# Will this change to a Trainium2 kernel pass its check?

The kernel runs 3 model parts in a row (fnetl, yuan, dsdec) on the 8 cores of one Trainium2 chip. It is written with Tile and Bass and kept as a source tree under src/, which a build step joins into one file. The check builds it, runs it in the instruction-level simulator with the race detector on, and compares the outputs with a reference. The source before the change passes.

## The change

~~~diff
--- a/src/common/layout.py
+++ b/src/common/layout.py
@@ -1,19 +1,11 @@
 from src.common.stream import Load
-NAMES = {"": "yuan", "3": "dsdec"}
-EARLY = 3
 def cols(block):
     return slice(128 * block, 128 * block + 128)
-def load(kit, place, name, pieces=1, columns=slice(None)):
+def load(kit, place, name, pieces=1):
     a, src = kit.arena[place], kit.ins[name]
     blocks = src.shape[0] // 128
-    whole, step = src[:, columns].rearrange("(k p) f -> p k f", k=blocks), blocks // pieces
+    whole, step = src[:, :].rearrange("(k p) f -> p k f", k=blocks), blocks // pieces
     return [Load(place, a, a[:, i : i + step, :], whole[:, i : i + step, :]) for i in range(0, blocks, step)]
-def gate_up_loads(kit, layer, early, pieces):
-    columns, half = (slice(0, 128 * EARLY), "A") if early else (slice(128 * EARLY, None), "B")
-    gate = load(kit, f"WG{half}{layer}", f"{NAMES[layer]}_w_gate", pieces, columns)
-    up = load(kit, f"WU{half}{layer}", f"{NAMES[layer]}_w_up", pieces, columns)
-    return [one for pair in zip(gate, up) for one in pair]
-def gate_up(kit, layer, which, k, first, count):
-    half, start = ("A", 0) if first < 128 * EARLY else ("B", 128 * EARLY)
-    return kit.arena[f"{which}{half}{layer}"][:, k, first - start : first - start + count]
+def paired(first, second):
+    return [one for pair in zip(first, second) for one in pair]
 
--- a/src/common/plan.py
+++ b/src/common/plan.py
@@ -60,17 +60,15 @@
     "X1B1": ("W2", 4480, (128, 4, 80), bf),
     "VB": ("W7", 0, (128, 8, 80), bf),
     "Y0T": ("W8", 0, (128, 8, 80), bf),
-    "Y0G": ("B", 8192, (80, 8, 1024), bf),
+    "Y0G": ("C", 0, (80, 8, 1024), bf),
     "SUM0": ("H", 2048, (128, 8, 320), bf),
     "SUM1": ("H", 7168, (128, 8, 320), bf),
     "OUT0": ("OUT", 0, (128, 8, 320), bf),
     "OUT1": ("OUT", 5120, (128, 8, 320), bf),
     "IN0": ("IN", 0, (128, 8, 320), bf),
     "IN1": ("IN", 5120, (128, 8, 320), bf),
-    "WGA": ("A", 0, (128, 16, 384), bf),
-    "WUA": ("A", 12288, (128, 16, 384), bf),
-    "WGB": ("A", 24576, (128, 16, 304), bf),
-    "WUB": ("A", 34304, (128, 16, 304), bf),
+    "WG": ("A", 0, (128, 16, 688), bf),
+    "WU": ("A", 22016, (128, 16, 688), bf),
     "WQ": ("B", 0, (128, 16, 256), bf),
     "WK": ("B", 8192, (128, 16, 256), bf),
     "WV": ("B", 16384, (128, 16, 256), bf),
@@ -105,10 +103,8 @@
     "XM": ("W11", 0, (128, 16, 24), bf),
     "P240": ("W7", 0, (128, 8, 24), bf),
     "P241": ("W7", 384, (128, 8, 24), bf),
-    "WGA3": ("A", 0, (128, 16, 384), bf),
-    "WUA3": ("A", 12288, (128, 16, 384), bf),
-    "WGB3": ("A", 24576, (128, 16, 300), bf),
-    "WUB3": ("A", 34304, (128, 16, 300), bf),
+    "WG3": ("A", 0, (128, 16, 684), bf),
+    "WU3": ("A", 21888, (128, 16, 684), bf),
     "LATT0": ("B", 0, (128, 4, 1024), bf),
     "LATT1": ("B", 8192, (128, 4, 1024), bf),
     "LATT2": ("B", 16384, (128, 4, 1024), bf),
--- a/src/dsdec/loads.py
+++ b/src/dsdec/loads.py
@@ -20,7 +20,7 @@
     out.append(Load("GCR", a["GCR"], a["GCR"][:, :], ins["dsdec_g_c"][:].unsqueeze(0).to_broadcast([3, 512])))
     src = ins["dsdec_w_o"]
     out += [Load("WO3", a["WO3"], a["WO3"][:, h, :], src[128 * h : 128 * h + 128, :]) for h in range(2)]
-    out += layout.gate_up_loads(kit, "3", True, 2) + layout.gate_up_loads(kit, "3", False, 2)
+    out += layout.paired(layout.load(kit, "WG3", "dsdec_w_gate", 4), layout.load(kit, "WU3", "dsdec_w_up", 4))
     wd, src = a["WDN"], ins["dsdec_w_down"]
     out += [Load("WD3", wd, wd[:, k, :], src[128 * k : 128 * k + 128, :]) for k in range(5)]
     return out + [Load("WD3", wd, wd[: HID - 640, 5, :], src[640:HID, :])]
--- a/src/dsdec/stage_cache.py
+++ b/src/dsdec/stage_cache.py
@@ -3,7 +3,8 @@
 from src.common.layout import cols
 from src.dsdec.config import KC, MINE, TILES
 ALU, BF = mybir.AluOpType, mybir.dt.bfloat16
-def turn_tiles(kit, banks, jobs):
+FED_AFTER = 4
+def turn_tiles(kit, banks, jobs, feed=None):
     nc, a, pe = kit.nc, kit.arena, kit.pe
     left = []
     for n, (dst, tiles, rows) in enumerate(jobs):
@@ -17,11 +18,13 @@
         line, engine = (kit.dve, nc.vector) if n % 2 else (kit.act, nc.scalar)
         copy = nc.vector.tensor_copy if n % 2 else nc.scalar.copy
         pe.hold(engine, pe.tick(ins))
+        if feed and n == FED_AFTER:
+            kit.stream.feed(feed, after=(pe, pe.n))
         left.append((line, line.tick(copy(dst, out))))
 def turn_first(kit):
     a, pe, act, dve = kit.arena, kit.pe, kit.act, kit.dve
     with kit.section("dsdec_turn") as s:
-        turn_tiles(kit, range(7), sequence_jobs(kit, 0))
+        turn_tiles(kit, range(7), sequence_jobs(kit, 0), feed=24.6)
         s.last()
         s.ends(pe, *a.get("LAT0", "ROT0", "CB"))
         s.ends(act, *a.get("LATT0", "ROTT0"))
@@ -30,7 +33,6 @@
 def run(kit):
     nc, a, pe, act, dve = kit.nc, kit.arena, kit.pe, kit.act, kit.dve
     with kit.section("dsdec_prepare") as s:
-        kit.stream.feed(12.3, after=(kit.pool, kit.pool.tick(nc.gpsimd.nop())))
         nc.vector.memset(a["QP"][:], 0.0)
         turn = nc.vector.tensor_scalar_mul(a["M3"][:64, 64:128], a["CB"][:64, TURN_D : TURN_D + 64], a["TURN3"][:64, 1:2])
         dve.tick(turn)
@@ -38,7 +40,7 @@
         m3, cos = a["M3"][:64, 0:64], a["TURN3"][:64, 0:1]
         dve.tick(nc.vector.scalar_tensor_tensor(m3, a["CB"][:64, IDENT : IDENT + 64], cos, a["M3"][:64, 64:128], ALU.mult, ALU.add))
         jobs = [(a["WUKT"][:, h, :], [a["WUK"][:, k, 128 * h : 128 * h + 128] for k in range(KC)], 128) for h in range(2)]
-        turn_tiles(kit, range(8), sum((sequence_jobs(kit, b) for b in range(1, MINE)), jobs))
+        turn_tiles(kit, range(8), sum((sequence_jobs(kit, b) for b in range(1, MINE)), jobs), feed=10.8)
         s.last()
         s.ends(pe, *a.get("WUK", "LAT1", "ROT1", "LAT2", "ROT2", "CB"))
         s.ends(act, *a.get("WUKT", "LATT1", "ROTT1", "LATT2", "ROTT2"))
--- a/src/dsdec/stage_ffn.py
+++ b/src/dsdec/stage_ffn.py
@@ -1,6 +1,6 @@
 from concourse import mybir
 from src.common import norm
-from src.common.layout import cols, gate_up
+from src.common.layout import cols
 from src.dsdec import small_norm
 from src.dsdec.config import B, FT, KD
 ACTF, MULT = mybir.ActivationFunctionType, mybir.AluOpType.mult
@@ -21,11 +21,10 @@
         tail, full = FT[5][1], []
         for m, (first, count) in enumerate(FT):
             at = 64 if count == tail else 0
-            outs = (gates[m // 3][:count, m % 3, :], "WG"), (ups[m // 3][at : at + count, m % 3, :], "WU")
+            outs = (gates[m // 3][:count, m % 3, :], "WG3"), (ups[m // 3][at : at + count, m % 3, :], "WU3")
             for k in range(KD):
-                for out, which in outs:
-                    w = gate_up(kit, "3", which, k, first, count)
-                    ins = nc.tensor.matmul(out, w, a["H3T"][:, k, :], start=k == 0, stop=k == KD - 1)
+                for out, name in outs:
+                    ins = nc.tensor.matmul(out, a[name][:, k, first : first + count], a["H3T"][:, k, :], start=k == 0, stop=k == KD - 1)
             if m == 0:
                 known, rate = small_norm.rate(kit, x4, a.bank(5, B))
                 nc.scalar.preload_act_table(ACTF.Silu)
@@ -60,7 +59,7 @@
             line.tick(copy(a[f"FS{part}"][:], out))
             s.ends(line, a[f"FS{part}"])
         s.last()
-        s.ends(pe, *a.get("X3T", "GO", "CB", "SQ3", "ONES_B", "WGA3", "WUA3", "WGB3", "WUB3", "HID3", "WDN"))
+        s.ends(pe, *a.get("X3T", "GO", "CB", "SQ3", "ONES_B", "WG3", "WU3", "HID3", "WDN"))
         s.ends(act, *a.get("SQ3", "LNR", "EPS", "SG3", "GT3"))
         s.ends(dve, *a.get("X4", "H3T", "LNR", "VECB", "SG3", "GT3", "HID3"))
         s.ends_all(pe, act, dve)
--- a/src/fnetl/stage_norm.py
+++ b/src/fnetl/stage_norm.py
@@ -9,7 +9,6 @@
         residual = [a["X1R"][:, 4 * h : 4 * h + 4, :].rearrange("p m t -> p (m t)") for h in range(2)]
         for part in range(2):
             fold.start(kit, part, residual[part])
-        kit.warm(s, 3, 3.6)
         full = [fold.receive(kit, s, part, part) for part in range(2)]
         sums = [a.bank(6, 80), a.bank(7, 80)]
         count, rate = norm.centered(kit, full, [a.bank(0, 320), a.bank(1, 320)], sums, vec(kit, "fnetl_g_b0"))
--- a/src/schedule.py
+++ b/src/schedule.py
@@ -43,16 +43,17 @@
 def yuan(kit):
     nc, a, exchange, send = kit.nc, kit.arena, kit.exchange, kit.exchange.send
     send(gather(flat(a["ZR"]), a["GZ"][:]), gather(a["LNZ"][:, 40:80], a["RATEZ"][:]))
-    stage_attention.run(kit)
+    with exchange.over(a["Y0G"], rooted=True):
+        stage_attention.run(kit)
+        send(to_root(a["Y0R"][:80, :], a["Y0G"][:], lambda r: a["Y0G"][:, r, :]))
     with exchange.over(*a.get("SUM0", "SUM1", "IN0", "IN1", "RATE")):
         scatter_parts(kit)
         yuan_norm.run(kit)
         exchange.start(*halves(kit, "H2T"), gather(a["LNR"][:, 80:120], a["RATE"][:]))
         stage_cache.turn_first(kit)
         exchange.arrive(block=True)
+    store(kit, kit.outs[0][:, :], a["Y0G"][:], nc.gpsimd)
     yuan_ffn.run(kit)
-    send(to_root(a["Y0R"][:80, :], a["Y0G"][:], lambda r: a["Y0G"][:, r, :]))
-    store(kit, kit.outs[0][:, :], a["Y0G"][:], nc.gpsimd)
     last_rows = [gather(flat(a[f"P24{part}"]), a[f"GX{part}"][:]) for part in range(2)]
     rows = [scatter(a[f"OUT{part}"][:], a[f"IN{part}"][:]) for part in range(2)]
     send(*(x for pair in zip(last_rows, rows) for x in pair))
--- a/src/yuan/attend.py
+++ b/src/yuan/attend.py
@@ -128,7 +128,8 @@
     turned = heads[1].turned_leave(full, dve, nc.vector)
     pe.hold(nc.scalar, mixed)
     act.hold(nc.tensor, act.tick(nc.scalar.copy(a["MIX"][:, 0, :], a.bank(MIXED[0], T))))
-    kit.stream.hold(nc.tensor, "WO")
+    pe.hold(nc.gpsimd, mixed)
+    kit.pool.tick(nc.gpsimd.nop())
     for m in range(AHEAD // 2):
         output(0, m)
     dve.hold(nc.tensor, turned)
--- a/src/yuan/loads.py
+++ b/src/yuan/loads.py
@@ -13,7 +13,8 @@
     for place, name in (("WK", "yuan_w_k"), ("WQ", "yuan_w_q"), ("WV", "yuan_w_v")):
         out += layout.load(kit, place, name)
     out += angles(kit) + layout.load(kit, "WO", "yuan_w_o")
-    out += layout.gate_up_loads(kit, "", True, 2) + dsdec_loads.sequence(kit, 0) + layout.gate_up_loads(kit, "", False, 2)
+    out += layout.paired(layout.load(kit, "WG", "yuan_w_gate", 4), layout.load(kit, "WU", "yuan_w_up", 4))
+    out += dsdec_loads.sequence(kit, 0)
     wd, src = kit.arena["WDN"], kit.ins["yuan_w_down"]
     out += [Load("WDN", wd, wd[:, k, :], src[128 * k : 128 * k + 128, :]) for k in range(5)]
     return out + [Load("WDN", wd, wd[at : at + HID - 640, 5, :], src[640:HID, :]) for at in (0, 64)]
--- a/src/yuan/prepare.py
+++ b/src/yuan/prepare.py
@@ -22,6 +22,8 @@
 def turn_angles(kit, banks):
     nc, a, pe, dve = kit.nc, kit.arena, kit.pe, kit.dve
     with kit.section("yuan_angles") as s:
+        kit.warm(s, 7, 3.6)
+        kit.stream.feed(19, after=(pe, pe.n))
         turned = []
         for c, bank in enumerate(banks):
             out = a.bank(bank, 320)
--- a/src/yuan/stage_ffn.py
+++ b/src/yuan/stage_ffn.py
@@ -1,6 +1,6 @@
 from concourse import mybir
 from src.common import evacuate, norm
-from src.common.layout import EARLY, cols, gate_up
+from src.common.layout import cols
 from src.yuan.config import FT, KD, LATE, ROWS, T
 SILU, MULT = mybir.ActivationFunctionType.Silu, mybir.AluOpType.mult
 BANKS = ((0, 1), (2, 3), (4, 5), (6, 7))
@@ -17,21 +17,19 @@
         def products(m, part):
             first, count = FT[m]
             for k in range(KD // 2):
-                for out, which in zip(outputs(m), ("WG", "WU")):
+                for out, name in zip(outputs(m), ("WG", "WU")):
                     ins = nc.tensor.matmul(
-                        out, gate_up(kit, "", which, KD // 2 * part + k, first, count), parts[part][:, :, k, :],
+                        out, a[name][:, KD // 2 * part + k, first : first + count], parts[part][:, :, k, :],
                         start=part == 0 and k == 0, stop=part == 1 and k == KD // 2 - 1,
                     )
             return ins
-        kit.stream.feed(until="WO3", after=(kit.pool, kit.pool.tick(nc.gpsimd.nop())))
-        for m in range(EARLY):
-            products(m, 0)
+        for m in range(4):
+            ins = products(m, 0)
+            if m == 0:
+                kit.stream.feed(until="WO3", after=(pe, pe.tick(ins)))
         for m, (first, count) in enumerate(FT):
             if m >= 4:
                 dve.hold(nc.tensor, made[m - 4])
-            if m == EARLY:
-                kit.stream.hold(nc.tensor, "WGB", "WUB")
-            if m >= EARLY:
                 products(m, 0)
             full = pe.tick(products(m, 1))
             (gate, up), scaled, gated = outputs(m), a["GT"][:count, m % 2], a["SG"][:count, m % 2, :]
@@ -47,7 +45,8 @@
             made.append(dve.tick(nc.vector.tensor_tensor(a["HID"][:count, m, :], gated, scaled[:, 1, :], MULT)))
         s.ends(act, a["GT"])
         s.ends(dve, *a.get("GT", "RATE"))
-        s.ends(pe, *a.get("IN0", "IN1", "WGA", "WUA", "WGB", "WUB"))
+        s.ends(pe, *a.get("IN0", "IN1", "WG", "WU"))
+        kit.stream.feed(10.8, after=(pe, full))
         nc.scalar.preload_act_table_set(norm.TABLES)
         def product(blocks, outs):
             for m, out in zip(blocks, outs):
~~~

## Review

The diff moves Y0G to region C, sends it earlier, drops two stream holds, and merges the gate and up weights. What does the memory plan place in regions A, B and C, and which tiles share the bytes of Y0G?

~~~text
$ cat -n src/common/plan.py | sed -n '1,80p'
1	from concourse import mybir
2	bf, f32 = mybir.dt.bfloat16, mybir.dt.float32
3	REGIONS = {
4	    "K": 7552,
5	    "A": 44032,
6	    "B": 32768,
7	    "C": 24576,
8	    "D": 16384,
9	    "F": 27648,
10	    "H": 12288,
11	    "OUT": 10240,
12	    "IN": 10240,
13	    "W1": 2560,
14	    "W2": 6144,
15	    "W6": 4864,
16	    "W7": 1280,
17	    "W8": 1280,
18	    "W9": 1664,
19	    "W11": 4096,
20	    "W12": 768,
21	    "W13": 2304,
22	}
23	PLACES = {
24	    "CB": ("K", 0, (128, 640), bf),
25	    "ONES_B": ("K", 1280, (128, 128), bf),
26	    "IDF": ("K", 1536, (128, 128), f32),
27	    "VECB": ("K", 2048, (128, 108), bf),
28	    "YGA": ("K", 2272, (128, 16), f32),
29	    "EPS": ("K", 2336, (128, 1), f32),
30	    "TURN3": ("K", 2368, (128, 2), bf),
31	    "COS2": ("K", 2400, (128, 320), bf),
32	    "SIN2": ("K", 3040, (128, 320), bf),
33	    "M3": ("K", 3680, (128, 128), bf),
34	    "STAT": ("K", 4064, (128, 64), f32),
35	    "LNR": ("K", 4320, (128, 160), f32),
36	    "GCR": ("K", 4960, (3, 512), bf),
37	    "QP": ("K", 5984, (128, 5, 3, 32), bf),
38	    "MASK": ("K", 7488, (128, 1), f32),
39	    "ZERO": ("K", 6976, (128, 256), bf),
40	    "X": ("A", 0, (128, 5, 1024), bf),
41	    "CD": ("A", 10240, (128, 8, 1024), bf),
42	    "SD": ("A", 26624, (128, 8, 1024), bf),
43	    "CT": ("C", 0, (128, 2, 640), bf),
44	    "X1R": ("C", 0, (128, 8, 80), f32),
45	    "CTT": ("C", 2560, (128, 5, 160), bf),
46	    "PT": ("C", 4160, (128, 8, 2, 80), bf),
47	    "XO": ("C", 6720, (128, 1024), bf),
48	    "TABF": ("C", 8768, (128, 512), f32),
49	    "VECR": ("C", 10816, (128, 128), bf),
50	    "CSN": ("C", 11584, (80, 2, 4, 64), bf),
51	    "Y0R": ("W11", 2048, (128, 1024), bf),
52	    "H1": ("C", 15360, (128, 4, 640), bf),
53	    "WU1": ("D", 0, (128, 8, 512), bf),
54	    "WD1": ("D", 8192, (128, 4, 1024), bf),
55	    "FOLD": ("H", 0, (128, 4, 256), bf),
56	    "VS": ("W1", 0, (128, 8, 80), f32),
57	    "CV": ("W2", 0, (128, 8, 80), f32),
58	    "SQ": ("W2", 2560, (128, 8, 80), bf),
59	    "X1B0": ("W2", 3840, (128, 4, 80), bf),
60	    "X1B1": ("W2", 4480, (128, 4, 80), bf),
61	    "VB": ("W7", 0, (128, 8, 80), bf),
62	    "Y0T": ("W8", 0, (128, 8, 80), bf),
63	    "Y0G": ("B", 8192, (80, 8, 1024), bf),
64	    "SUM0": ("H", 2048, (128, 8, 320), bf),
65	    "SUM1": ("H", 7168, (128, 8, 320), bf),
66	    "OUT0": ("OUT", 0, (128, 8, 320), bf),
67	    "OUT1": ("OUT", 5120, (128, 8, 320), bf),
68	    "IN0": ("IN", 0, (128, 8, 320), bf),
69	    "IN1": ("IN", 5120, (128, 8, 320), bf),
70	    "WGA": ("A", 0, (128, 16, 384), bf),
71	    "WUA": ("A", 12288, (128, 16, 384), bf),
72	    "WGB": ("A", 24576, (128, 16, 304), bf),
73	    "WUB": ("A", 34304, (128, 16, 304), bf),
74	    "WQ": ("B", 0, (128, 16, 256), bf),
75	    "WK": ("B", 8192, (128, 16, 256), bf),
76	    "WV": ("B", 16384, (128, 16, 256), bf),
77	    "WO": ("B", 24576, (128, 2, 2048), bf),
78	    "WDN": ("C", 0, (128, 6, 2048), bf),
79	    "ZR": ("W12", 0, (128, 8, 40), bf),
80	    "LNZ": ("K", 4960, (128, 80), f32),
~~~

Y0G would move from B 8192 to C 0, with 8 times 1024 elements, inside WDN at C 0 with 6 times 2048 elements. The memory plan's first half showed the regions but not the streams. Where is the stream class with feed and hold defined and called?

~~~text
$ grep -rnE 'stream\.|class |def feed|def hold' src
src/schedule.py:23:    kit.stream.plan(fnetl_loads.plan(kit), yuan_loads.plan(kit), dsdec_loads.plan(kit))
src/schedule.py:27:    assert not kit.stream.pending, kit.stream.pending[0].key
src/common/section.py:1:class Section:
src/common/section.py:10:        self.kit.stream.enter(self)
src/common/kit.py:6:class Kit:
src/common/arena.py:5:class Arena:
src/common/lines.py:1:class Line:
src/common/lines.py:10:    def hold(self, engine, count=None):
src/common/stream.py:7:class Stream:
src/common/stream.py:21:    def feed(self, size=None, *, until=None, after=None):
src/common/stream.py:47:    def hold(self, engine, *keys):
src/common/constants.py:42:    kit.stream.aside(engine, loads + extra)
src/common/constants.py:44:    nc, dve, a, hold = kit.nc, kit.dve, kit.arena, kit.stream.hold
src/common/constants.py:53:    kit.stream.hold(nc.tensor, "VECR")
src/common/exchange.py:7:class Part(NamedTuple):
src/common/exchange.py:22:class Exchange:
src/build.py:43:class Module:
src/build.py:112:            self.edit(n.lineno, line.index(n.name.encode(), line.index(b"class " if isinstance(n, ast.ClassDef) else b"def ", n.col_offset) + 4), n.name, self.prefix + n.name)
src/fnetl/stage_rows.py:14:        kit.stream.feed(until="WU1")
src/fnetl/stage_ffn.py:50:    kit.stream.hold(nc.tensor, "WD1")
src/fnetl/stage_ffn.py:86:        kit.stream.feed(until="CSN", after=(pe, 3))
src/fnetl/dft.py:7:    nc, a, pe, act, dve, hold = kit.nc, kit.arena, kit.pe, kit.act, kit.dve, kit.stream.hold
src/dsdec/stage_cache.py:33:        kit.stream.feed(12.3, after=(kit.pool, kit.pool.tick(nc.gpsimd.nop())))
src/yuan/project.py:8:class Projection:
src/yuan/stage_ffn.py:26:        kit.stream.feed(until="WO3", after=(kit.pool, kit.pool.tick(nc.gpsimd.nop())))
src/yuan/stage_ffn.py:33:                kit.stream.hold(nc.tensor, "WGB", "WUB")
src/yuan/stage_ffn.py:73:        kit.stream.hold(nc.tensor, "WDN")
src/yuan/stage_finish.py:11:            kit.stream.feed(until="WD3", after=(kit.pool, sent))
src/yuan/prepare.py:6:class FoldHalves:
src/yuan/prepare.py:15:                kit.stream.hold(nc.scalar, place)
src/yuan/attend.py:11:class Head:
src/yuan/attend.py:79:    kit.stream.feed(until="ROT0", after=(kit.pool, kit.pool.tick(nc.gpsimd.nop())))
src/yuan/attend.py:131:    kit.stream.hold(nc.tensor, "WO")
~~~

The grep placed Stream in src/common/stream.py. How does feed pick loads, and how does hold wait?

~~~text
$ cat -n src/common/stream.py | sed -n '1,80p'
1	from collections import namedtuple
2	RING = 12
3	Load = namedtuple("Load", "key target dst src")
4	Ticket = namedtuple("Ticket", "section sem value")
5	def kilobytes(load):
6	    return load.dst.free_nbytes() / 1024
7	class Stream:
8	    def __init__(self, tc):
9	        self.nc = tc.nc
10	        self.sems = [tc.alloc_semaphore(f"stream_{i}") for i in range(RING)]
11	        self.counts = [0] * RING
12	        self.turn = 0
13	        self.section = None
14	        self.pending, self.tickets = [], {}
15	        self.side, self.side_count = tc.alloc_semaphore("stream_side"), 0
16	    def enter(self, section):
17	        self.section, self.counts, self.side_count = section, [0] * RING, 0
18	    def plan(self, *lists):
19	        for loads in lists:
20	            self.pending += loads
21	    def feed(self, size=None, *, until=None, after=None):
22	        if after:
23	            after[0].hold(self.nc.sync, after[1])
24	        if until:
25	            size = sum(map(kilobytes, self.pending[: 1 + max(i for i, x in enumerate(self.pending) if x.key == until)]))
26	        while self.pending and size >= kilobytes(self.pending[0]) - 0.01:
27	            load = self.pending.pop(0)
28	            size -= kilobytes(load)
29	            self.start(load)
30	    def aside(self, engine, loads):
31	        for load in loads:
32	            engine.dma_start(load.dst, load.src).then_inc(self.side, 16)
33	        self.side_count += 16 * len(loads)
34	        for load in loads:
35	            self.section.at(self.side, self.side_count, (load.target,))
36	            self.tickets[load.key] = [Ticket(self.section, self.side, self.side_count)]
37	    def start(self, load):
38	        engine = self.nc.sync
39	        i = self.turn % RING
40	        self.turn += 1
41	        if self.counts[i]:
42	            engine.wait_ge(self.sems[i], self.counts[i])
43	        engine.dma_start(load.dst, load.src).then_inc(self.sems[i], 16)
44	        self.counts[i] += 16
45	        self.section.at(self.sems[i], self.counts[i], (load.target,))
46	        self.tickets.setdefault(load.key, []).append(Ticket(self.section, self.sems[i], self.counts[i]))
47	    def hold(self, engine, *keys):
48	        for ticket in (t for key in keys for t in self.tickets[key]):
49	            if ticket.section is self.section:
50	                engine.wait_ge(ticket.sem, ticket.value)
~~~

The stream has a ring of 12 semaphores and one more for aside, with counts that restart per section, and a feed with after= makes nc.sync wait for a line count. The diff moves the send and the store of Y0G in src/schedule.py. What is the order of sections, sends and stores there before the change?

~~~text
$ cat -n src/schedule.py | sed -n '1,80p'
1	from concourse import mybir
2	from src.common.exchange import gather, scatter, scatter_rows, scatter_tokens, to_root
3	from src.common.kit import Kit
4	from src.dsdec import config as dsdec_config
5	from src.dsdec import loads as dsdec_loads
6	from src.dsdec import stage_attend, stage_cache, stage_enter, stage_out, stage_queries
7	from src.dsdec import stage_ffn as dsdec_ffn
8	from src.dsdec import stage_finish as dsdec_finish
9	from src.fnetl import config as fnetl_config
10	from src.fnetl import loads as fnetl_loads
11	from src.fnetl import stage_ffn, stage_norm, stage_rows
12	from src.yuan import config as yuan_config
13	from src.yuan import loads as yuan_loads
14	from src.yuan import prepare, stage_attention, stage_finish
15	from src.yuan import stage_ffn as yuan_ffn
16	from src.yuan import stage_norm as yuan_norm
17	def spec():
18	    return {**fnetl_config.SPEC, **yuan_config.SPEC, **dsdec_config.SPEC}
19	def flat(t):
20	    return t[:].rearrange("p m t -> p (m t)")
21	def run(tc, ins, outs):
22	    kit = Kit(tc, ins, outs)
23	    kit.stream.plan(fnetl_loads.plan(kit), yuan_loads.plan(kit), dsdec_loads.plan(kit))
24	    fnetl(kit)
25	    yuan(kit)
26	    dsdec(kit)
27	    assert not kit.stream.pending, kit.stream.pending[0].key
28	def halves(kit, name):
29	    return (gather(flat(kit.arena[f"{name}{part}"]), kit.arena[f"IN{part}"][:]) for part in range(2))
30	def scatter_parts(kit):
31	    kit.exchange.send(*(scatter(kit.arena[f"OUT{part}"][:], kit.arena[f"SUM{part}"][:]) for part in range(2)))
32	def store(kit, out, rows, engine):
33	    out = out.rearrange("(r p) f -> p r f", r=8)
34	    for _ in kit.exchange.on_root([engine.engine]):
35	        engine.dma_start(out, rows)
36	def fnetl(kit):
37	    stage_rows.run(kit, kit.nc.scalar.partition_id())
38	    kit.exchange.send(*halves(kit, "X1B"))
39	    stage_ffn.run(kit)
40	    scatter_parts(kit)
41	    prepare.turn_angles(kit, (4, 5))
42	    stage_norm.run(kit)
43	def yuan(kit):
44	    nc, a, exchange, send = kit.nc, kit.arena, kit.exchange, kit.exchange.send
45	    send(gather(flat(a["ZR"]), a["GZ"][:]), gather(a["LNZ"][:, 40:80], a["RATEZ"][:]))
46	    stage_attention.run(kit)
47	    with exchange.over(*a.get("SUM0", "SUM1", "IN0", "IN1", "RATE")):
48	        scatter_parts(kit)
49	        yuan_norm.run(kit)
50	        exchange.start(*halves(kit, "H2T"), gather(a["LNR"][:, 80:120], a["RATE"][:]))
51	        stage_cache.turn_first(kit)
52	        exchange.arrive(block=True)
53	    yuan_ffn.run(kit)
54	    send(to_root(a["Y0R"][:80, :], a["Y0G"][:], lambda r: a["Y0G"][:, r, :]))
55	    store(kit, kit.outs[0][:, :], a["Y0G"][:], nc.gpsimd)
56	    last_rows = [gather(flat(a[f"P24{part}"]), a[f"GX{part}"][:]) for part in range(2)]
57	    rows = [scatter(a[f"OUT{part}"][:], a[f"IN{part}"][:]) for part in range(2)]
58	    send(*(x for pair in zip(last_rows, rows) for x in pair))
59	def dsdec(kit):
60	    nc, a, send = kit.nc, kit.arena, kit.exchange.send
61	    stage_cache.run(kit)
62	    stage_enter.run(kit)
63	    stage_queries.run(kit)
64	    send(scatter_tokens(a["QS"][:], a["GQ"][:]))
65	    stage_finish.run(kit, 0)
66	    rows = [to_root(a[f"Y1R{h}"][:40, :], a[f"Y1G{h}"][:], lambda r, h=h: a[f"Y1G{h}"][:, r, :]) for h in range(2)]
67	    contexts = [scatter_rows(a["CTX"][32 * b : 32 * b + 16, :], a["GC"][8 * b : 8 * b + 8]) for b in range(3)]
68	    with kit.exchange.over(a["Y1G0"], *(part.dst for part in contexts)):
69	        send(rows[0])
70	        stage_attend.run(kit)
71	        store(kit, kit.outs[1][:, :1024], a["Y1G0"][:], nc.sync)
72	        send(*contexts)
73	    stage_finish.run(kit, 1)
74	    stage_out.run(kit)
75	    send(gather(flat(a["OS"]), a["GO"][:]), rows[1])
76	    store(kit, kit.outs[1][:, 1024:], a["Y1G1"][:], nc.sync)
77	    dsdec_ffn.run(kit)
78	    send(*(to_root(flat(a[f"FS{part}"]), a[f"IN{part}"][:], lambda r, part=part: a[f"IN{part}"][:, r, 0:192]) for part in range(2)))
79	    dsdec_finish.run(kit)
80	    for part in range(2):
~~~

The grep showed feed and hold in src/yuan/attend.py at lines 79 and 131. What stands around the removed WO hold?

~~~text
$ cat -n src/yuan/attend.py | sed -n '70,149p'
70	        return line.tick(ins)
71	    def mix(self):
72	        a, out = self.kit.arena, self.kit.arena.bank(MIXED[self.head], T)
73	        for j, (first, rows) in enumerate(TT):
74	            v = a["V"][:rows, j, 128 * self.head : 128 * self.head + 128]
75	            ins = self.kit.nc.tensor.matmul(out[:, first:], v, a["PTT"][:rows, self.head, j, : T - first], start=j == 0, stop=j == 2)
76	        return self.kit.pe.tick(ins)
77	def run(kit, s, output):
78	    nc, a, pe, act, dve = kit.nc, kit.arena, kit.pe, kit.act, kit.dve
79	    kit.stream.feed(until="ROT0", after=(kit.pool, kit.pool.tick(nc.gpsimd.nop())))
80	    p, heads = Projection(kit, s), [Head(kit, 0), Head(kit, 1)]
81	    for j in range(4):
82	        p.raw(j)
83	    s.ends(pe, *a.get("GZ", "WK", "WQ"))
84	    p.scale_tables()
85	    p.product(0)
86	    p.product(1)
87	    p.rates(4)
88	    p.turn(0)
89	    p.turn(1)
90	    p.turn_leaves(0, act)
91	    p.turn_leaves(1, act)
92	    p.product(2)
93	    p.product(3)
94	    p.turn(2)
95	    p.turn_leaves(2, act)
96	    dve.hold(nc.tensor, p.by_block)
97	    act.hold(nc.tensor, p.rates_out)
98	    p.values(0)
99	    p.values_leave(0, act)
100	    act.hold(nc.tensor, p.turned[1][1])
101	    dve.hold(nc.tensor, p.products[2])
102	    heads[0].score()
103	    heads[0].maxima()
104	    p.turn(3)
105	    p.turn_leaves(3, dve)
106	    heads[0].exponentials()
107	    act.hold(nc.tensor, p.values_out[0][1])
108	    p.values(1)
109	    p.values_leave(1, act)
110	    act.hold(nc.tensor, p.turned[2][1])
111	    dve.hold(nc.tensor, p.turned[3][1])
112	    heads[1].score()
113	    heads[1].maxima()
114	    heads[1].exponentials()
115	    p.values(2)
116	    s.ends(pe, *a.get("GZC", "WV"))
117	    heads[0].normalise()
118	    p.values_leave(2, dve)
119	    act.hold(nc.tensor, heads[0].raised[0])
120	    full = heads[0].turn()
121	    turned = heads[0].turned_leave(full, act, nc.scalar)
122	    heads[1].normalise()
123	    for line, count in p.values_out:
124	        line.hold(nc.tensor, count)
125	    act.hold(nc.tensor, turned)
126	    mixed = heads[0].mix()
127	    full = heads[1].turn()
128	    turned = heads[1].turned_leave(full, dve, nc.vector)
129	    pe.hold(nc.scalar, mixed)
130	    act.hold(nc.tensor, act.tick(nc.scalar.copy(a["MIX"][:, 0, :], a.bank(MIXED[0], T))))
131	    kit.stream.hold(nc.tensor, "WO")
132	    for m in range(AHEAD // 2):
133	        output(0, m)
134	    dve.hold(nc.tensor, turned)
135	    pe.hold(nc.scalar, heads[1].mix())
136	    for m in range(AHEAD // 2, AHEAD):
137	        output(0, m)
138	    return act.tick(nc.scalar.copy(a["MIX"][:, 1, :], a.bank(MIXED[1], T)))
~~~

attend.py line 131 was the one WO hold on the PE. The grep placed the Arena class in src/common/arena.py. How does the arena allot a place that overlaps another?

~~~text
$ grep -rnE . src/common/arena.py
1:from concourse import mybir
2:from src.common.plan import PLACES, REGIONS
3:BANK = 512
4:SIZE = {mybir.dt.bfloat16: 2, mybir.dt.float32: 4}
5:class Arena:
6:    def __init__(self, nc):
7:        self.nc, self.placed = nc, {}
8:        total = sum(REGIONS.values())
9:        nc.alloc_sbuf_tensor("arena", [128, total], mybir.dt.uint8, align_bytes=64)
10:        base = nc.sbuf_base - total
11:        self.start = {}
12:        for name, size in REGIONS.items():
13:            self.start[name] = base
14:            base += size
15:        self.touched = set()
16:        self.used = set()
17:        self.banks = [nc.alloc_psum_tensor(f"bank{i}", [128, BANK], mybir.dt.float32) for i in range(8)]
18:    def __getitem__(self, name):
19:        self.used.add(name)
20:        if name not in self.placed:
21:            region, offset, shape, dtype = PLACES[name]
22:            size = SIZE[dtype]
23:            for n in shape[1:]:
24:                size *= n
25:            assert offset + size <= REGIONS[region], (name, offset + size, REGIONS[region])
26:            self.placed[name] = self.nc.alloc_sbuf_tensor_at(name, list(shape), dtype, offset=self.start[region] + offset)
27:        return self.placed[name]
28:    def get(self, *names):
29:        return [self[name] for name in names]
30:    def bank(self, i, cols, *, rows=128, at=0, dtype=mybir.dt.float32):
31:        self.touched.add(i)
32:        whole = self.banks[i][:]
33:        return (whole if dtype == mybir.dt.float32 else whole.bitcast(dtype))[:rows, at : at + cols]
~~~

Arena allocates uint8, so the plan's offsets are bytes: Y0G takes 8 times 1024 times 2, C 0 to 16384, and WDN takes C 0 to 24576. The hazards: WDN loaded over Y0G before its store, the WO read without hold. In which order are the yuan loads pending?

~~~text
$ cat -n src/yuan/loads.py | sed -n '1,25p'
1	from src.common import layout
2	from src.common.stream import Load
3	from src.dsdec import loads as dsdec_loads
4	from src.yuan.config import HID
5	def angles(kit):
6	    csn = kit.arena["CSN"]
7	    return [
8	        Load("CSN", csn, csn[:, c], kit.ins[name][:, :].rearrange("(i p) e -> p i e", i=4))
9	        for c, name in enumerate(("yuan_cos", "yuan_sin"))
10	    ]
11	def plan(kit):
12	    out = []
13	    for place, name in (("WK", "yuan_w_k"), ("WQ", "yuan_w_q"), ("WV", "yuan_w_v")):
14	        out += layout.load(kit, place, name)
15	    out += angles(kit) + layout.load(kit, "WO", "yuan_w_o")
16	    out += layout.gate_up_loads(kit, "", True, 2) + dsdec_loads.sequence(kit, 0) + layout.gate_up_loads(kit, "", False, 2)
17	    wd, src = kit.arena["WDN"], kit.ins["yuan_w_down"]
18	    out += [Load("WDN", wd, wd[:, k, :], src[128 * k : 128 * k + 128, :]) for k in range(5)]
19	    return out + [Load("WDN", wd, wd[at : at + HID - 640, 5, :], src[640:HID, :]) for at in (0, 64)]
~~~

What does dsdec/loads.py put into sequence(kit, 0), which the yuan plan takes in, and into the plan after WDN?

~~~text
$ cat -n src/dsdec/loads.py | sed -n '1,30p'
1	from src.common import layout
2	from src.common.stream import Load
3	from src.dsdec.config import HID, KC, MINE, TILES
4	def sequence(kit, b):
5	    a, ins = kit.arena, kit.ins
6	    whole = ins["dsdec_lat_past"][b].rearrange("(p t) c -> p t c", t=TILES)
7	    out = [Load(f"LAT{b}", a[f"LAT{b}"], a[f"LAT{b}"][:, t : t + 4], whole[:, t : t + 4]) for t in (0, 4)]
8	    return out + [Load(f"ROT{b}", a[f"ROT{b}"], a[f"ROT{b}"][:], ins["dsdec_rot_past"][b].rearrange("(p t) c -> p t c", t=TILES))]
9	def angles(kit):
10	    t, out = kit.arena["TURN3"], []
11	    for c, name in enumerate(("dsdec_cos", "dsdec_sin")):
12	        out += [Load("TURN3", t, t[32 * h : 32 * h + 32, c : c + 1], kit.ins[name][:, :].rearrange("o e -> e o")) for h in range(2)]
13	    return out
14	def latent(kit, place, name):
15	    return Load(place, kit.arena[place], kit.arena[place][:], kit.ins[name][:, :, :].rearrange("(k p) h e -> p k (h e)", k=KC))
16	def plan(kit):
17	    a, ins, out = kit.arena, kit.ins, angles(kit) + sum((sequence(kit, b) for b in range(1, MINE)), [])
18	    out += [latent(kit, "WUK", "dsdec_w_uk"), latent(kit, "WUV", "dsdec_w_uv")]
19	    out += layout.load(kit, "WQ3", "dsdec_w_q") + layout.load(kit, "WKV", "dsdec_w_kv")
20	    out.append(Load("GCR", a["GCR"], a["GCR"][:, :], ins["dsdec_g_c"][:].unsqueeze(0).to_broadcast([3, 512])))
21	    src = ins["dsdec_w_o"]
22	    out += [Load("WO3", a["WO3"], a["WO3"][:, h, :], src[128 * h : 128 * h + 128, :]) for h in range(2)]
23	    out += layout.gate_up_loads(kit, "3", True, 2) + layout.gate_up_loads(kit, "3", False, 2)
24	    wd, src = a["WDN"], ins["dsdec_w_down"]
25	    out += [Load("WD3", wd, wd[:, k, :], src[128 * k : 128 * k + 128, :]) for k in range(5)]
26	    return out + [Load("WD3", wd, wd[: HID - 640, 5, :], src[640:HID, :])]
~~~

The pending list after CSN is WO, WG with WU, LAT0, ROT0, then seven WDN loads of 4 kilobytes. The diff adds a feed of 24.6 kilobytes inside turn_tiles of src/dsdec/stage_cache.py. What do turn_tiles, sequence_jobs, turn_first and run hold there before the change?

~~~text
$ cat -n src/dsdec/stage_cache.py | sed -n '1,55p'
1	from concourse import mybir
2	from src.common.constants import IDENT, TURN_D
3	from src.common.layout import cols
4	from src.dsdec.config import KC, MINE, TILES
5	ALU, BF = mybir.AluOpType, mybir.dt.bfloat16
6	def turn_tiles(kit, banks, jobs):
7	    nc, a, pe = kit.nc, kit.arena, kit.pe
8	    left = []
9	    for n, (dst, tiles, rows) in enumerate(jobs):
10	        if n >= len(banks):
11	            line, count = left[n - len(banks)]
12	            line.hold(nc.tensor, count)
13	        width = 128 * len(tiles)
14	        out = a.bank(banks[n % len(banks)], width, rows=rows, dtype=BF)
15	        for j, tile in enumerate(tiles):
16	            ins = nc.tensor.transpose(out[:, 128 * j : 128 * j + 128], tile, a["CB"][:, :128])
17	        line, engine = (kit.dve, nc.vector) if n % 2 else (kit.act, nc.scalar)
18	        copy = nc.vector.tensor_copy if n % 2 else nc.scalar.copy
19	        pe.hold(engine, pe.tick(ins))
20	        left.append((line, line.tick(copy(dst, out))))
21	def turn_first(kit):
22	    a, pe, act, dve = kit.arena, kit.pe, kit.act, kit.dve
23	    with kit.section("dsdec_turn") as s:
24	        turn_tiles(kit, range(7), sequence_jobs(kit, 0))
25	        s.last()
26	        s.ends(pe, *a.get("LAT0", "ROT0", "CB"))
27	        s.ends(act, *a.get("LATT0", "ROTT0"))
28	        s.ends(dve, *a.get("LATT0", "ROTT0"))
29	        s.ends_all(pe, act, dve)
30	def run(kit):
31	    nc, a, pe, act, dve = kit.nc, kit.arena, kit.pe, kit.act, kit.dve
32	    with kit.section("dsdec_prepare") as s:
33	        kit.stream.feed(12.3, after=(kit.pool, kit.pool.tick(nc.gpsimd.nop())))
34	        nc.vector.memset(a["QP"][:], 0.0)
35	        turn = nc.vector.tensor_scalar_mul(a["M3"][:64, 64:128], a["CB"][:64, TURN_D : TURN_D + 64], a["TURN3"][:64, 1:2])
36	        dve.tick(turn)
37	        dve.chain()
38	        m3, cos = a["M3"][:64, 0:64], a["TURN3"][:64, 0:1]
39	        dve.tick(nc.vector.scalar_tensor_tensor(m3, a["CB"][:64, IDENT : IDENT + 64], cos, a["M3"][:64, 64:128], ALU.mult, ALU.add))
40	        jobs = [(a["WUKT"][:, h, :], [a["WUK"][:, k, 128 * h : 128 * h + 128] for k in range(KC)], 128) for h in range(2)]
41	        turn_tiles(kit, range(8), sum((sequence_jobs(kit, b) for b in range(1, MINE)), jobs))
42	        s.last()
43	        s.ends(pe, *a.get("WUK", "LAT1", "ROT1", "LAT2", "ROT2", "CB"))
44	        s.ends(act, *a.get("WUKT", "LATT1", "ROTT1", "LATT2", "ROTT2"))
45	        s.ends(dve, *a.get("WUKT", "LATT1", "ROTT1", "LATT2", "ROTT2", "QP", "M3", "TURN3"))
46	        s.ends_all(pe, act, dve)
47	def sequence_jobs(kit, b):
48	    a, jobs = kit.arena, []
49	    for k in range(KC):
50	        tiles = [a[f"LAT{b}"][:, t, cols(k)] for t in range(TILES)]
51	        jobs.append((a[f"LATT{b}"][:, k, :], tiles, 128))
52	    return jobs + [(a[f"ROTT{b}"][:64, :], [a[f"ROT{b}"][:, t, :] for t in range(TILES)], 64)]
~~~

24.6 admits six of the seven WDN loads inside dsdec_turn, ahead of the store of Y0G. That is the main hazard. Where do the docs name aliases of alloc_sbuf_tensor_at?

~~~text
$ grep -rnE 'alias|overlap|uninit|unwritten|alloc_sbuf_tensor_at|another tensor|bad read' docs
(library or docs, not printed)
~~~

The docs grep pointed to docs/trainium-docs/programming-models/02-tile.md line 154 on aliases of alloc_sbuf_tensor_at. How does Tile order accesses to Y0G and WDN, which share bytes under two names?

~~~text
$ cat -n docs/trainium-docs/programming-models/02-tile.md | sed -n '148,166p'
(library or docs, not printed)
~~~

Outside the body of a section with done= and at its edges, uses of two tensors that alloc_sbuf_tensor_at put on shared bytes under different names are ordered as if they met on one tensor (line 154). The changed schedule.py stores Y0G after turn_first, which feeds WDN. What does src/yuan/stage_ffn.py hold before the change, so that its new feeds can be placed?

~~~text
$ cat -n src/yuan/stage_ffn.py | sed -n '1,80p'
1	from concourse import mybir
2	from src.common import evacuate, norm
3	from src.common.layout import EARLY, cols, gate_up
4	from src.yuan.config import FT, KD, LATE, ROWS, T
5	SILU, MULT = mybir.ActivationFunctionType.Silu, mybir.AluOpType.mult
6	BANKS = ((0, 1), (2, 3), (4, 5), (6, 7))
7	SHORT = FT[-1][1]
8	def run(kit):
9	    nc, a, pe, act, dve = kit.nc, kit.arena, kit.pe, kit.act, kit.dve
10	    with kit.section("yuan_ffn") as s:
11	        parts = [a[f"IN{part}"][:].rearrange("p r (k t) -> p r k t", k=KD // 2) for part in range(2)]
12	        made = []
13	        def outputs(m):
14	            count, up_from = FT[m][1], 64 if FT[m][1] <= 64 else 0
15	            gate, up = (a.bank(bank, T) for bank in BANKS[m % 4])
16	            return gate[:count, :], up[up_from : up_from + count, :]
17	        def products(m, part):
18	            first, count = FT[m]
19	            for k in range(KD // 2):
20	                for out, which in zip(outputs(m), ("WG", "WU")):
21	                    ins = nc.tensor.matmul(
22	                        out, gate_up(kit, "", which, KD // 2 * part + k, first, count), parts[part][:, :, k, :],
23	                        start=part == 0 and k == 0, stop=part == 1 and k == KD // 2 - 1,
24	                    )
25	            return ins
26	        kit.stream.feed(until="WO3", after=(kit.pool, kit.pool.tick(nc.gpsimd.nop())))
27	        for m in range(EARLY):
28	            products(m, 0)
29	        for m, (first, count) in enumerate(FT):
30	            if m >= 4:
31	                dve.hold(nc.tensor, made[m - 4])
32	            if m == EARLY:
33	                kit.stream.hold(nc.tensor, "WGB", "WUB")
34	            if m >= EARLY:
35	                products(m, 0)
36	            full = pe.tick(products(m, 1))
37	            (gate, up), scaled, gated = outputs(m), a["GT"][:count, m % 2], a["SG"][:count, m % 2, :]
38	            pe.hold(nc.vector, full)
39	            rate = a["RATE"][:count].rearrange("p r t -> p (r t)")
40	            over = dve.tick(nc.vector.tensor_tensor(scaled[:, 0, :], gate, rate, MULT))
41	            dve.tick(nc.vector.tensor_tensor(scaled[:, 1, :], up, rate, MULT))
42	            dve.hold(nc.scalar, over)
43	            act.hold(nc.vector, act.tick(nc.scalar.activation(gated, scaled[:, 0, :], SILU)))
44	            dve.chain()
45	            if m == len(FT) - 1:
46	                nc.vector.tensor_tensor(a["HID"][64 : 64 + count, m, :], gated, scaled[:, 1, :], MULT)
47	            made.append(dve.tick(nc.vector.tensor_tensor(a["HID"][:count, m, :], gated, scaled[:, 1, :], MULT)))
48	        s.ends(act, a["GT"])
49	        s.ends(dve, *a.get("GT", "RATE"))
50	        s.ends(pe, *a.get("IN0", "IN1", "WGA", "WUA", "WGB", "WUB"))
51	        nc.scalar.preload_act_table_set(norm.TABLES)
52	        def product(blocks, outs):
53	            for m, out in zip(blocks, outs):
54	                for k in range(len(FT) - 1):
55	                    if m == 0:
56	                        dve.hold(nc.tensor, made[k])
57	                    nc.tensor.matmul(out, a["WDN"][:, k, cols(m)], a["HID"][:, k, :], start=k == 0, stop=False)
58	            if blocks[0] == 0:
59	                dve.hold(nc.tensor, made[-1])
60	            for half, m, out in zip((slice(0, SHORT), slice(64, 64 + SHORT)), blocks, outs):
61	                nc.tensor.matmul(out, a["WDN"][half, len(FT) - 1, cols(m)], a["HID"][half, len(FT) - 1, :], start=False, stop=False)
62	            return [
63	                nc.tensor.matmul(out[:, T - 24 :], a["CB"][:, :128], a["XM"][:, m, :], start=False, stop=True)
64	                for m, out in zip(blocks, outs)
65	            ]
66	        def last_rows(part):
67	            act.hold(nc.vector)
68	            dve.chain()
69	            late = a[f"OUT{part}"][:, 7, :].rearrange("p (m t) -> p m t", m=8)[:, :, LATE:]
70	            dve.tick(nc.vector.tensor_copy(a[f"P24{part}"][:], late))
71	            s.ends(dve, a[f"P24{part}"])
72	        dve.hold(nc.tensor, made[2])
73	        kit.stream.hold(nc.tensor, "WDN")
74	        evacuate.by_receiver(kit, s, KD, (4, 5, 6, 7, 0, 1, 2, 3), product, per_part=8, tokens=ROWS, after_part=last_rows)
75	        s.last()
76	        s.ends(pe, *a.get("HID", "WDN", "XM", "CB"))
77	        s.ends(act, a["SG"])
78	        s.ends(dve, *a.get("SG", "HID"))
79	        s.ends_all(pe, act, dve)
~~~

The lines on yuan_ffn show products for m of four and up behind holds, so the PSUM banks stay ordered, and WDN is awaited at line 73. What reports a read of overwritten bytes was not seen. Does the changed kernel store Y0G after WDN has taken its bytes, and how does the check name it?

## Verdict

1. The change moves Y0G to C 0, sends it right after attention, stores it after dsdec_turn, merges the gate and up weights, and feeds loads earlier.
2. Plan offsets are bytes (arena.py lines 21 to 26). Y0G takes 8*1024*2 = 16384, C 0 to 16384. WDN takes 6*2048*2 = 24576 from C 0. Before, Y0G lay in B, apart from WDN.
3. yuan/loads.py in its new order: after feed(until="ROT0") in attention, the next pending loads are the WDN pieces of 4 kilobytes. feed=24.6 in turn_first starts six, and the first four cover all of Y0G's bytes.
4. schedule.py now calls store(Y0G) after turn_first. The order of the code is arrival, WDN loads, store. Nothing races, but the root stores weights instead of Y0G. This risk weighs most and likely fires.
5. WO: feed(19) admits WO 8 plus gate and up 5.375 each, 18.75, in yuan_angles, an earlier section than attention, where hold would wait for nothing (stream.py lines 49 and 50); the dropped hold is harmless.
6. WG3 and WU3 over WG and WU: the feed waits for PE count full, after the last product.
7. The read finds another tensor's bytes: bad read likely, wrong values if the simulator keeps no owner.

Forecast: bad read.

## The check

~~~text
tile_stack_fnetl_yuan_dsdec.py: 41 modules, 1882 lines
E   concourse.bass_interp.WorkerFailure: Worker process crashed during simulation: 1 (exit code 1)
E   Worker 1 raised RuntimeError: Attempt to read data for sbuf tensor timed_kernel/Y0G_1097 (id: 75) accessed memory that's potentially conflicting with
E     - timed_kernel/WDN_111 (debug: Some(OpDebugInfo(OpDebugInfoData { op_name: None, tensorizer_id: None, filename: Some("tile_stack_fnetl_yuan_dsdec.py"), lineno: Some(259), bass_funcname: Some("common_arena__Arena.__getitem__"), kernel_name: Some("test_tile_stack_fnetl_yuan_dsdec:timed_kernel"), 
E    [len(self.mem_ids) = 138]
E   caused by RuntimeError: in instruction I-1788: OpDebugInfo(OpDebugInfoData { op_name: None, tensorizer_id: None, filename: Some("tile_stack_fnetl_yuan_dsdec.py"), lineno: Some(1828), bass_funcname: Some("schedule__store"), kernel_name: Some("test_tile_stack_fnetl_yuan_dsdec:timed_kernel"), 
1 failed
~~~

## Finding the cause

Worker 1, core 0, raised at the store of Y0G, reading memory in conflict with WDN. What exact lines stand around the send and the store in the changed src/schedule.py?

~~~text
$ cat -n src/schedule.py | sed -n '43,62p'
43	def yuan(kit):
44	    nc, a, exchange, send = kit.nc, kit.arena, kit.exchange, kit.exchange.send
45	    send(gather(flat(a["ZR"]), a["GZ"][:]), gather(a["LNZ"][:, 40:80], a["RATEZ"][:]))
46	    with exchange.over(a["Y0G"], rooted=True):
47	        stage_attention.run(kit)
48	        send(to_root(a["Y0R"][:80, :], a["Y0G"][:], lambda r: a["Y0G"][:, r, :]))
49	    with exchange.over(*a.get("SUM0", "SUM1", "IN0", "IN1", "RATE")):
50	        scatter_parts(kit)
51	        yuan_norm.run(kit)
52	        exchange.start(*halves(kit, "H2T"), gather(a["LNR"][:, 80:120], a["RATE"][:]))
53	        stage_cache.turn_first(kit)
54	        exchange.arrive(block=True)
55	    store(kit, kit.outs[0][:, :], a["Y0G"][:], nc.gpsimd)
56	    yuan_ffn.run(kit)
57	    last_rows = [gather(flat(a[f"P24{part}"]), a[f"GX{part}"][:]) for part in range(2)]
58	    rows = [scatter(a[f"OUT{part}"][:], a[f"IN{part}"][:]) for part in range(2)]
59	    send(*(x for pair in zip(last_rows, rows) for x in pair))
60	def dsdec(kit):
61	    nc, a, send = kit.nc, kit.arena, kit.exchange.send
62	    stage_cache.run(kit)
~~~

Which other workers or tensors does check.log list, so that a second cause could be told apart?

~~~text
$ grep -rnE 'raised|Attempt to read|RaceCondition|SemaphoreRace|deadlock' check.log
33:RuntimeError: Attempt to read data for sbuf tensor timed_kernel/Y0G_1097 (id: 75) accessed memory that's potentially conflicting with
50:E   Worker 1 raised RuntimeError: Attempt to read data for sbuf tensor timed_kernel/Y0G_1097 (id: 75) accessed memory that's potentially conflicting with
~~~

Which tensors of region C besides WDN, namely CT, CTT, PT, XO, TABF, VECR, CSN, X1R and H1, are used in src/, and in which files?

~~~text
$ grep -rnE '"(CT|CTT|PT|XO|TABF|VECR|CSN|X1R|H1)"' src
src/common/constants.py:37:    return Load("IDF", a["IDF"], a["IDF"][:], table[:, 0:128]), Load("TABF", a["TABF"], a["TABF"][:], table[:, 128:640])
src/common/constants.py:39:    ins, rows, loads = kit.ins, kit.arena["VECR"], []
src/common/constants.py:41:        loads.append(Load("VECR", rows, rows[at : at + blocks, :], ins[name][:].rearrange("(r w) -> r w", w=128)))
src/common/constants.py:53:    kit.stream.hold(nc.tensor, "VECR")
src/common/constants.py:55:    pe.hold(nc.vector, pe.tick(nc.tensor.transpose(turned, a["VECR"][:ROWS, :], a["CB"][:ROWS, :ROWS])))
src/common/constants.py:60:    kit.dve.tick(kit.nc.vector.tensor_copy(kit.arena["CB"][:, 128:640], kit.arena["TABF"][:]))
src/common/plan.py:43:    "CT": ("C", 0, (128, 2, 640), bf),
src/common/plan.py:44:    "X1R": ("C", 0, (128, 8, 80), f32),
src/common/plan.py:45:    "CTT": ("C", 2560, (128, 5, 160), bf),
src/common/plan.py:46:    "PT": ("C", 4160, (128, 8, 2, 80), bf),
src/common/plan.py:47:    "XO": ("C", 6720, (128, 1024), bf),
src/common/plan.py:48:    "TABF": ("C", 8768, (128, 512), f32),
src/common/plan.py:49:    "VECR": ("C", 10816, (128, 128), bf),
src/common/plan.py:50:    "CSN": ("C", 11584, (80, 2, 4, 64), bf),
src/common/plan.py:52:    "H1": ("C", 15360, (128, 4, 640), bf),
src/fnetl/stage_rows.py:13:        constants.start_vectors(kit, nc.scalar, [Load("XO", a["XO"], a["XO"][:ROWS, :], own), mask])
src/fnetl/stage_rows.py:28:        s.ends(pe, *a.get("CB", "CT", "CTT", "X", "XO", "CD", "SD", "PT", "VECR", "VB", "SQ", "ONES_B"))
src/fnetl/stage_rows.py:29:        s.ends(act, *a.get("PT", "VB", "VS", "CV", "SQ", "LNR", "EPS"))
src/fnetl/stage_rows.py:30:        s.ends(dve, *a.get("IDF", "CB", "VECB", "YGA", "ONES_B", "EPS", "ZERO", "CTT", "PT", "VB", "VS", "CV", "LNR"))
src/fnetl/stage_ffn.py:15:    pool.tick(nc.gpsimd.tensor_tensor(a["X1R"][:], a["CV"][:], rate, ALU.mult))
src/fnetl/stage_ffn.py:17:    pool.tick(nc.gpsimd.tensor_tensor(a["X1R"][:], a["X1R"][:], norm.along(both, ROWS), ALU.add))
src/fnetl/stage_ffn.py:44:                    ins = nc.scalar.activation(a["H1"][:, m, HALF * h : HALF * h + HALF], a.bank(2 * m + h, HALF), GELU, bias=bias[:, m : m + 1])
src/fnetl/stage_ffn.py:61:                    a.bank(bank, HALF), a["WD1"][:, k, cols(m)], a["H1"][:, k, HALF * h : HALF * h + HALF],
src/fnetl/stage_ffn.py:80:        s.ends(pool, a["X1R"])
src/fnetl/stage_ffn.py:83:        s.ends(dve, *a.get("TABF", "CB"))
src/fnetl/stage_ffn.py:86:        kit.stream.feed(until="CSN", after=(pe, 3))
src/fnetl/stage_ffn.py:96:        s.ends(pe, *a.get("H1", "WD1", "VECB"))
src/fnetl/stage_ffn.py:97:        s.ends(act, *a.get("H1", "STAT", "WK", "WQ", "WV", "FOLD", "YGA"))
src/fnetl/dft.py:8:    ident, ctt, pt = a["CB"], a["CTT"], a["PT"]
src/fnetl/dft.py:15:            ins = nc.tensor.transpose(turned[:, at : at + 80], a["CT"][:80, c, 128 * i : 128 * i + 128], ident[:80, :80])
src/fnetl/dft.py:47:    hold(nc.tensor, "XO")
src/fnetl/dft.py:50:            value(m), a["XO"][:80, cols(m)], ident[:80, :80], start=m % 4 == 0, stop=False, skip_group_check=True
src/fnetl/loads.py:7:    out = [identity] + [Load(f"CT{c}", a["CT"], a["CT"][:80, c, :], ins[name][:, :]) for c, name in enumerate(("fnetl_cos_t", "fnetl_sin_t"))]
src/fnetl/stage_norm.py:9:        residual = [a["X1R"][:, 4 * h : 4 * h + 4, :].rearrange("p m t -> p (m t)") for h in range(2)]
src/fnetl/stage_norm.py:27:        s.ends(pe, *a.get("CB", "IDF", "X1R", "VB", "SQ", "SQ2", "ONES_B", "Y0T"))
src/yuan/prepare.py:32:                    ins = nc.tensor.matmul(out[half, 80 * i : 80 * i + 80], a["CSN"][:, c, i, :], a["CB"][:80, :80], start=True, stop=True)
src/yuan/prepare.py:38:        s.ends(pe, *a.get("CSN", "CB"))
src/yuan/loads.py:6:    csn = kit.arena["CSN"]
src/yuan/loads.py:8:        Load("CSN", csn, csn[:, c], kit.ins[name][:, :].rearrange("(i p) e -> p i e", i=4))
~~~

The grep over src/ showed the named older tensors of C used in fnetl, constants, yuan/loads and yuan/prepare, ahead of attention, so WDN is the conflict in question. Does a store issued straight after the send, ahead of turn_first, read Y0G before WDN takes its bytes?

The message names a read of Y0G in schedule.store that finds bytes written through WDN. plan.py places Y0G at C 0 to 16384 and WDN at C 0 to 24576. In src/schedule.py, line 48 sends Y0G, line 53 runs turn_first, and line 55 stores Y0G. turn_first now feeds 24.6 kilobytes; after ROT0 the pending loads are WDN pieces of 4 kilobytes, so six start, and the first four cover Y0G's 16384 bytes. The order of the code is arrival, WDN loads, store. The root therefore reads weights. The change's move of Y0G to C together with feed=24.6 ahead of the store set it off. The store is moved before turn_first, ahead of the WDN loads.

~~~diff
--- a/src/schedule.py
+++ b/src/schedule.py
@@ -46,13 +46,13 @@
     with exchange.over(a["Y0G"], rooted=True):
         stage_attention.run(kit)
         send(to_root(a["Y0R"][:80, :], a["Y0G"][:], lambda r: a["Y0G"][:, r, :]))
+    store(kit, kit.outs[0][:, :], a["Y0G"][:], nc.gpsimd)
     with exchange.over(*a.get("SUM0", "SUM1", "IN0", "IN1", "RATE")):
         scatter_parts(kit)
         yuan_norm.run(kit)
         exchange.start(*halves(kit, "H2T"), gather(a["LNR"][:, 80:120], a["RATE"][:]))
         stage_cache.turn_first(kit)
         exchange.arrive(block=True)
-    store(kit, kit.outs[0][:, :], a["Y0G"][:], nc.gpsimd)
     yuan_ffn.run(kit)
     last_rows = [gather(flat(a[f"P24{part}"]), a[f"GX{part}"][:]) for part in range(2)]
     rows = [scatter(a[f"OUT{part}"][:], a[f"IN{part}"][:]) for part in range(2)]
~~~

The store on the root reads Y0G before dsdec_turn loads WDN over it, and Tile makes those loads wait for the store. The Y0G message should go away and the kernel likely passes, with the early feeds kept.

~~~text
tile_stack_fnetl_yuan_dsdec.py: 41 modules, 1882 lines
Relative error of output 0 in the simulator: 2.731e-03
Relative error of output 1 in the simulator: 6.054e-03
Relative error of output 2 in the simulator: 7.227e-03
1 passed
~~~

The fix was run again with one part left out at a time (lines of the changed kernel):
- src/schedule.py:49: needed; without it: E   AssertionError: relative error 1.000000e+00 > 2e-2 in output 0
- src/schedule.py:55: needed; without it: E   concourse.bass_interp.WorkerFailure: Worker process crashed during simulation: 1 (exit code 1)

## Why

In the changed plan.py, Y0G takes bytes 0 to 16384 of region C, inside WDN's 0 to 24576. After the feed until ROT0, the next pending loads are WDN pieces of 4 kilobytes. The feed of 24.6 in turn_first starts six, and the first four cover Y0G's bytes. src/schedule.py stored Y0G after turn_first, so worker 1, core 0, read bytes last written through WDN, as its message says. With the store moved ahead of turn_first the kernel passed; with the late store left in as well, a worker crashed again. The runs did not test the new place or the new feed alone.

In these runs, storing Y0G ahead of a later tile's writes to its bytes held (LATT1 and LATT2 before the change, WDN in the version that passed), while storing it after the WDN loads failed.

Read before the verdict: src/common/plan.py:1-80, src/common/stream.py:1-80, src/schedule.py:1-80, src/yuan/attend.py:70-149, src/yuan/loads.py:1-25, src/dsdec/loads.py:1-30, src/dsdec/stage_cache.py:1-55, docs/trainium-docs/programming-models/02-tile.md:148-166, src/yuan/stage_ffn.py:1-80.
